# Will this change to a Trainium2 kernel pass its check?

The kernel runs 3 model parts in a row (internlm, longf, tinymoe) on the 8 cores of one Trainium2 chip. It is written with Tile and Bass and kept as a source tree under src/, which a build step joins into one file. The check builds it, runs it in the instruction-level simulator with the race detector on, and compares the outputs with a reference. The source before the change passes.

## The change

~~~diff
--- a/src/schedule.py
+++ b/src/schedule.py
@@ -63,9 +63,10 @@
         def flip_tokens(j):
             tokens2.keep_rows(k, p, self.one, j)
             tokens2.flip_tokens(k, p, self.one, j)
-        def open_links():
-            arrivals = (p.near_mix_all, *p.near_parts, p.mix_all, p.midT_all, p.parts)
-            self.connect([t[:] for t in arrivals] + [p.y_rows[:, :]], 7, "rows")
+        def near_links():
+            self.connect([t[:] for t in (p.near_mix_all, *p.near_parts)], 3, "near")
+        def own_links():
+            self.connect([t[:] for t in (p.mix_all, p.midT_all, p.parts)] + [p.y_rows[:, :]], 4, "own")
         group = attention2.near_group()
         tile = attention2.tile_group
         near_steps = (
@@ -97,7 +98,7 @@
             "X": flip_tokens,
             "P": lambda j: qkv2.project(k, p, j),
             "H": lambda j: qkv2.flip_heads(k, p, j),
-            "Q": open_links,
+            "Q": lambda n: (near_links, own_links, self.output_links)[n](),
             "q": lambda: self.load(loads2.head_loads(k, p, self.pool_core)),
             "b": lambda: self.load(loads2.bias_loads(k, p, self.core)),
             "r": lambda: self.load(loads2.row_loads(k, p)),
@@ -112,6 +113,8 @@
             "u": lambda f: own.lift(k, p, f),
             "d": lambda s: own.lower(k, p, s),
         }
+    def output_links(self):
+        self.connect([self.three.parts[:], self.three.y_all[:]], 2, "output")
     def tinymoe(self):
         k, p = self.k, self.three
         rows = self.two.near_y[:]
@@ -126,7 +129,6 @@
             experts3.lower(k, p, x, hidden[x], self.sums)
         def last():
             output3.partial(k, p, self.sums, rows)
-            self.connect([p.parts[:], p.y_all[:]], 2)
             output3.reduce(k, self.link, p)
         token_steps = (
             lambda: tokens3.flip_tokens(k, p, rows),
--- a/src/score.py
+++ b/src/score.py
@@ -7,15 +7,15 @@
 V3 K4 g0 g1 S4 O2 O3 T4 V4 N
 """
 CROSSING = """
-O0 X0 P0 H0 X1 P1 H1 g2 g3 w0
+O0 X0 P0 H0 X1 P1 H1 O4 Q0 w0
 """
 LONGF = """
-X2 x1 Y0@1 U1@1 P2 H2 a0 n0 O4 Q M B a1 a2 t0 v0 w1
-x2 Y1@2 E2@2 n1 t1 v1 X3 P3 H3
-n2 n3 n4 n5 w2 t2 v2 w3 t3 v3 W o0
-n6 o1 o2 U2 U3 Y2 U4 U0
+X2 x1 Y0@1 U1@1 P2 H2 a0 g2 g3 n0 M B a1 a2 t0 v0
+n1 x2 Y1@2 E2@2 w1 t1 v1
+n2 n3 n4 n5 Q1 X3 P3 H3 w2 w3 t2 v2 t3 v3 W o0
+n6 o1 U2 U3 Y2 U4 U0
 """
 TINYMOE = """
-m0 m1 L0 m2 A0 L1 D0 A1 E3 Y3 u0 u1 u2 d0 d1 d2 d3 d4 d5 o3 L2 D1 A2 o4 E4 Y4 D2 L3 A3 L4 D3 A4 D4 Z
+m0 m1 L0 m2 A0 o2 L1 D0 A1 E3 Y3 u0 u1 u2 d0 d1 d2 d3 d4 d5 o3 D1 L2 A2 o4 E4 Y4 D2 L3 Q2 A3 L4 D3 A4 D4 Z
 """
 
~~~

## Review

Nothing is printed yet. The diff splits open_links in src/schedule.py into near_links (Q0) and own_links (Q1), moves the output connect out of last() into Q2, and gives each of the three connects its own name and count. What do the lines around that hunk show of the step letters, and of who runs before the links are set up?

~~~text
$ cat -n src/schedule.py | sed -n '1,80p'
1	import re
2	from contextlib import ExitStack
3	from src import score
4	from src.common.exchange import exchange
5	from src.common.program import Program
6	from src.internlm import attention as attention1
7	from src.internlm import loads as loads1
8	from src.internlm import output as output1
9	from src.internlm import qkv as qkv1
10	from src.internlm import tokens as tokens1
11	from src.internlm.config import STEPS as STEPS1
12	from src.internlm.config import TILES as TILES1
13	from src.internlm.plan import Plan as Plan1
14	from src.longf import attention as attention2
15	from src.longf import loads as loads2
16	from src.longf import near, own
17	from src.longf import qkv as qkv2
18	from src.longf import tokens as tokens2
19	from src.longf.plan import Plan as Plan2
20	from src.tinymoe import experts as experts3
21	from src.tinymoe import loads as loads3
22	from src.tinymoe import output as output3
23	from src.tinymoe import tokens as tokens3
24	from src.tinymoe.plan import Plan as Plan3
25	QUARTER = STEPS1 // 4
26	class Schedule:
27	    def __init__(self, k):
28	        self.k, self.core, self.pool_core = k, k.nc.sync.partition_id(), k.nc.gpsimd.partition_id()
29	        self.one, self.two, self.three = Plan1(k), Plan2(k), Plan3(k)
30	        self.links = ExitStack()
31	        self.link = self.mark = None
32	        self.steps = self.internlm() | self.longf() | self.tinymoe()
33	    def connect(self, outs, sends, stream=None):
34	        self.links.close()
35	        self.link = self.links.enter_context(exchange(self.k.tc, outs, sends, stream))
36	    def play(self, words):
37	        for word in words.split():
38	            name, numbers, mark = re.fullmatch(r"([A-Za-z])(\d*)(?:@(\d+))?", word).groups()
39	            self.mark = mark and int(mark)
40	            self.steps[name](*map(int, numbers))
41	    def load(self, loads):
42	        self.k.stream.load(loads, self.mark)
43	    def begin(self):
44	        self.load(loads1.first_loads(self.k, self.one))
45	        self.connect([t[:] for t in self.one.mix_all + self.one.y_all], 2 * TILES1)
46	    def internlm(self):
47	        k, p = self.k, self.one
48	        return {
49	            "I": lambda: self.load(loads1.output_loads(k, p)),
50	            "R": lambda i: tokens1.statistics(k, p, i, self.pool_core),
51	            "F": lambda i: tokens1.flip_tokens(k, p, i),
52	            "G": lambda c: tokens1.fold_gain(k, p, c),
53	            "J": lambda i, q: qkv1.project(k, p, i, range(q * QUARTER, (q + 1) * QUARTER)),
54	            "K": lambda i: qkv1.flip_heads(k, p, i),
55	            "S": lambda i: attention1.weigh(k, p, i),
56	            "T": lambda i: attention1.flip_weights(k, p, i),
57	            "V": lambda i: attention1.mix_values(k, self.link, p, i),
58	            "O": lambda i: output1.project_out(k, self.link, p, i),
59	            "U": lambda i: output1.store_output(k, p, i),
60	        }
61	    def longf(self):
62	        k, p = self.k, self.two
63	        def flip_tokens(j):
64	            tokens2.keep_rows(k, p, self.one, j)
65	            tokens2.flip_tokens(k, p, self.one, j)
66	        def open_links():
67	            arrivals = (p.near_mix_all, *p.near_parts, p.mix_all, p.midT_all, p.parts)
68	            self.connect([t[:] for t in arrivals] + [p.y_rows[:, :]], 7, "rows")
69	        group = attention2.near_group()
70	        tile = attention2.tile_group
71	        near_steps = (
72	            lambda: near.begin_projection(k, p, self.one),
73	            lambda: near.end_projection(k, p),
74	            lambda: near.flip_mid(k, p),
75	            lambda: near.lift(k, p),
76	            lambda: near.begin_lower(k, p),
77	            lambda: near.lower(k, self.link, p),
78	            lambda: near.finish(k, p),
79	        )
80	        near_attention = (
~~~

The lines show that connect (33-35) closes the old exchange before it enters a new one, with outs, sends and stream, and that near.lower takes self.link. Line 4 imports exchange from src/common/exchange.py. What does that context do at enter, send and close?

~~~text
$ cat -n src/common/exchange.py | sed -n '1,80p'
1	from contextlib import contextmanager
2	from src.common.types import CHIP
3	class Exchange:
4	    def __init__(self, handle):
5	        self.handle, self.used = handle, 0
6	    def _send(self, out, src, **pattern):
7	        sem = self.handle.sems[self.used]
8	        self.used += 1
9	        got = self.handle.remote_dma_broadcast_einops(out, src, remote_sem=sem, **pattern)
10	        self.handle.wait_inc(sem, got, acquire=[out])
11	    def gather(self, out, src, pattern, **sizes):
12	        self._send(out, src, repeat=pattern, sizes=sizes)
13	    def scatter(self, out, src, pattern, **sizes):
14	        self._send(out, src, rearrange=pattern, sizes=sizes)
15	@contextmanager
16	def exchange(tc, outs, sends, stream=None):
17	    with tc.collective(replica_groups=CHIP, shared_outs=outs, sems=sends, stream=stream) as handle:
18	        yield Exchange(handle)
~~~

Line 35 of src/schedule.py gives the exchange its outs, sends and stream; the text of src/common/exchange.py was asked for just before this. What do the remaining lines of src/schedule.py show of which step sends, and of what B, M, W, w, v, m, o, O, Y and Z call?

~~~text
$ cat -n src/schedule.py | sed -n '80,159p'
80	        near_attention = (
81	            lambda: attention2.weigh(k, p, group),
82	            lambda: attention2.flip_weights(k, p, group),
83	            lambda: (attention2.mix_values(k, p, group, p.near_mix[:]), attention2.gather_near(self.link, p)),
84	        )
85	        own_steps = (
86	            lambda: attention2.scatter_own(self.link, p),
87	            lambda: own.project(k, p),
88	            lambda: own.gather_mid(k, self.link, p),
89	            lambda: own.scatter_parts(self.link, p),
90	            lambda: (own.finish(k, self.link, p), own.store_output(k, p)),
91	        )
92	        return {
93	            "x": lambda n: k.marks.mark(n),
94	            "C": lambda: k.consts.late(),
95	            "N": lambda: near.constants(k, p),
96	            "g": lambda n: near.spread_norm(k, p, n),
97	            "X": flip_tokens,
98	            "P": lambda j: qkv2.project(k, p, j),
99	            "H": lambda j: qkv2.flip_heads(k, p, j),
100	            "Q": open_links,
101	            "q": lambda: self.load(loads2.head_loads(k, p, self.pool_core)),
102	            "b": lambda: self.load(loads2.bias_loads(k, p, self.core)),
103	            "r": lambda: self.load(loads2.row_loads(k, p)),
104	            "B": lambda: self.load(loads2.step_bias_loads(k, p)),
105	            "W": lambda: self.load(loads2.own_loads(k, p, self.core)),
106	            "w": lambda j: attention2.weigh(k, p, tile(j)),
107	            "t": lambda j: attention2.flip_weights(k, p, tile(j)),
108	            "v": lambda j: attention2.mix_values(k, p, tile(j), p.mix[:, j * 128 : (j + 1) * 128]),
109	            "a": lambda n: near_attention[n](),
110	            "n": lambda n: near_steps[n](),
111	            "o": lambda n: own_steps[n](),
112	            "u": lambda f: own.lift(k, p, f),
113	            "d": lambda s: own.lower(k, p, s),
114	        }
115	    def tinymoe(self):
116	        k, p = self.k, self.three
117	        rows = self.two.near_y[:]
118	        sums, hidden = {}, {}
119	        def lift(x):
120	            sums[x] = experts3.lift(k, p, x)
121	        def gate(x):
122	            hidden[x] = experts3.gate(k, p, x, sums[x])
123	        def lower(x):
124	            if x == 0:
125	                self.sums = experts3.output_banks(k)
126	            experts3.lower(k, p, x, hidden[x], self.sums)
127	        def last():
128	            output3.partial(k, p, self.sums, rows)
129	            self.connect([p.parts[:], p.y_all[:]], 2)
130	            output3.reduce(k, self.link, p)
131	        token_steps = (
132	            lambda: tokens3.flip_tokens(k, p, rows),
133	            lambda: tokens3.scales(k, p, rows),
134	            lambda: tokens3.factors(k, p),
135	        )
136	        return {
137	            "M": lambda: self.load(loads3.small_loads(k, p)),
138	            "E": lambda x: self.load(loads3.lift_loads(k, p, x)),
139	            "Y": lambda x: self.load(loads3.lower_loads(k, p, x)),
140	            "m": lambda n: token_steps[n](),
141	            "L": lift,
142	            "A": gate,
143	            "D": lower,
144	            "Z": last,
145	        }
146	def run(tc, ins, outs, stack):
147	    with tc.manual_schedule():
148	        s = Schedule(Program(tc, ins, outs, stack))
149	        s.begin()
150	        for words in (score.INTERNLM, score.CROSSING, score.LONGF, score.TINYMOE):
151	            s.play(words)
152	        s.links.close()
~~~

The exchange takes sems[used] per send and calls wait_inc with acquire of out; each connect opens a tc.collective. In schedule.py a2, n5, o0, o2, o3 and o4 receive self.link, g is near.spread_norm. What does src/longf/near.py write in spread_norm, which order does it expect after g2 g3 moved, and how many sends has lower?

~~~text
$ cat -n src/longf/near.py | sed -n '1,80p'
1	from src.common.consts import MASKED, keep
2	from src.common.evac import copy
3	from src.common.norms import add_parts, layer_norm
4	from src.common.pe import chain, cut, flip
5	from src.common.types import ALU, BF16, F32, FN, P
6	from src.longf.config import EPS, HIDDEN_STEPS, NEAR, NEAR_PARTS, NORMS, ROW_DOWN, ROW_NORMS, ROW_O, ROWS, STEPS, WIDTH, WINDOW, WORKERS
7	from src.longf.tokens import rows_of
8	COLUMNS = (slice(0, NEAR_PARTS[0]), slice(NEAR_PARTS[0], WIDTH))
9	BANKS = [NEAR, 2 * NEAR_PARTS[0]]
10	def constants(k, plan):
11	    nc = k.nc
12	    for n, pick in enumerate(plan.picks):
13	        nc.gpsimd.memset(pick[:], 1.0)
14	        keep(nc, pick[:], -2, ALU.is_equal, n * P - 1, 1, 0.0)
15	    nc.gpsimd.memset(plan.near_mask[:], 0.0)
16	    keep(nc, plan.near_mask[:], 1, ALU.is_ge, WINDOW - 1, -2, MASKED)
17	    keep(nc, plan.near_mask[:], -1, ALU.is_ge, WINDOW + 1, 2, MASKED)
18	def wide_chain(k, out, pairs, start, stop, banks=COLUMNS):
19	    for columns in banks:
20	        chain(k.nc, out[:, columns], [(lhsT, rhs[:, columns]) for lhsT, rhs in pairs], start=start, stop=stop)
21	def begin_projection(k, plan, before):
22	    out = plan.near_out = k.near.take("near_out", BANKS, F32)
23	    bias = (k.consts.row(ROW_O, ROWS, NEAR), plan.rows[:])
24	    wide_chain(k, out, [bias, *((pick[:], rows_of(before, n)) for n, pick in enumerate(plan.picks))], True, False)
25	def spread_norm(k, plan, n):
26	    out = k.near.take("spread", [P, BANKS[1]], F32)
27	    wide_chain(k, out, [(k.consts.row(ROW_NORMS + n, ROWS, P), plan.rows[:])], True, True)
28	    copy(k.nc, "act" if n % 2 else "dve", plan.norms[:, n, :], out[:, 0:WIDTH])
29	def norm(k, plan, out, z, which):
30	    gain, bias = (plan.norms[:NEAR, NORMS.index(f"{x}_{which}"), :] for x in "gb")
31	    layer_norm(k.nc, out, z, gain, bias, EPS, plan.scratch.take(), plan.near_wide[:], k.consts.half[:])
32	def end_projection(k, plan):
33	    wide_chain(k, plan.near_out, [(plan.near_mix_all[:, r, :], plan.w_o[:, r, :]) for r in range(WORKERS)], False, True)
34	    norm(k, plan, plan.near_mid[:], plan.near_out[:, 0:WIDTH], "a")
35	def flip_mid(k, plan):
36	    bank = k.flips.take("flip", [P, STEPS, NEAR], BF16)
37	    flip(k.nc, bank, cut(plan.near_mid[:]), k.consts.ident)
38	    copy(k.nc, "dve", plan.near_midT[:], bank[:])
39	def lift(k, plan):
40	    bank = k.sums.take("near_hidden", [P, HIDDEN_STEPS, NEAR], F32)
41	    ones = k.consts.ident[0:HIDDEN_STEPS, 0:HIDDEN_STEPS].unsqueeze(2).to_broadcast([HIDDEN_STEPS, HIDDEN_STEPS, NEAR])
42	    k.nc.tensor.matmul(bank[:], lhsT=plan.b_up[:], rhs=ones, start=True, stop=False)
43	    for f in range(HIDDEN_STEPS):
44	        pairs = [(plan.w_up[:, s, f * P : (f + 1) * P], plan.near_midT[:, s, :]) for s in range(STEPS)]
45	        chain(k.nc, bank[:, f, :], pairs, start=False, stop=f == HIDDEN_STEPS - 1)
46	    k.nc.scalar.activation(plan.near_hidden[:], bank[:], FN.Gelu_apprx_tanh)
47	def begin_lower(k, plan):
48	    out = plan.near_down = k.near.take("near_down", BANKS, F32)
49	    bias = (k.consts.row(ROW_DOWN, ROWS, NEAR, k.consts.eighth), plan.rows[:])
50	    wide_chain(k, out, [bias, (k.consts.eighth[:NEAR, :NEAR], plan.near_mid[:])], True, False)
51	def lower(k, link, plan):
52	    pairs = [(plan.near_hidden[:, f, :], plan.w_down[:, f, :]) for f in range(HIDDEN_STEPS)]
53	    for columns, part, parts, engine in zip(COLUMNS, plan.near_part, plan.near_parts, ("act", "dve")):
54	        wide_chain(k, plan.near_down, pairs, False, True, [columns])
55	        copy(k.nc, engine, part[:], plan.near_down[:, columns])
56	        link.gather(parts[:], part[:], "R t c -> S t R c")
57	def finish(k, plan):
58	    for columns, parts in zip(COLUMNS, plan.near_parts):
59	        add_parts(k.nc, plan.near_sum[:, columns], parts[:])
60	    norm(k, plan, plan.near_y[:], plan.near_sum[:], "m")
~~~

The diff moves, among others, g2, g3, O4, w1, w3 and o2 in src/score.py, and the step tables of src/schedule.py name their calls (O at line 58, g, w and o at lines 92-114). What does the score before the change show as the whole order of these letters?

~~~text
$ cat -n src/score.py | sed -n '1,25p'
1	INTERNLM = """
2	R0 F0 G0 R1 I G1 b r E0 J00 J01 F1 J02 J03
3	q J10 J11 K0 J12 S0 J13 F2 T0 R2 E1
4	J20 V0 J21 K1 J22 S1 J23 F3 T1 R3 C
5	J30 V1 J31 K2 J32 S2 J33 F4 T2 R4
6	J40 V2 J41 K3 J42 S3 J43 O1 T3
7	V3 K4 g0 g1 S4 O2 O3 T4 V4 N
8	"""
9	CROSSING = """
10	O0 X0 P0 H0 X1 P1 H1 g2 g3 w0
11	"""
12	LONGF = """
13	X2 x1 Y0@1 U1@1 P2 H2 a0 n0 O4 Q M B a1 a2 t0 v0 w1
14	x2 Y1@2 E2@2 n1 t1 v1 X3 P3 H3
15	n2 n3 n4 n5 w2 t2 v2 w3 t3 v3 W o0
16	n6 o1 o2 U2 U3 Y2 U4 U0
17	"""
18	TINYMOE = """
19	m0 m1 L0 m2 A0 L1 D0 A1 E3 Y3 u0 u1 u2 d0 d1 d2 d3 d4 d5 o3 L2 D1 A2 o4 E4 Y4 D2 L3 A3 L4 D3 A4 D4 Z
20	"""
~~~

Lines 15-18 of src/common/exchange.py hand sends and stream to tc.collective. Which lines of the whole tree send through a link, name a stream, open a pool or mark a point, so that the three counts 3, 4 and 2 can be checked?

~~~text
$ grep -rnE '\.gather\(|\.scatter\(|collective|\.send\(|link\.|_pool\(|marks|partition_broadcast|stack_alloc|add_dep' src
src/tinymoe/output.py:13:    link.scatter(plan.parts[:], plan.part[:], "R t (S c) -> S t R c")
src/tinymoe/output.py:16:    link.gather(plan.y_all[:], plan.total[:], "R t c -> S t R c")
src/schedule.py:93:            "x": lambda n: k.marks.mark(n),
src/internlm/output.py:10:    link.gather(plan.y_all[i][:], y[:], "R t c -> S t R c")
src/internlm/attention.py:34:    link.gather(plan.mix_all[i][:], mix[:], "R e g t -> S e R g t")
src/common/arena.py:13:        self.pool = stack.enter_context(tc.sbuf_pool(name="arena", bufs=1))
src/common/arena.py:14:        self.banks = stack.enter_context(tc.psum_pool(name="banks", bufs=1))
src/common/stream.py:11:    def __init__(self, tc, marks, ring=24, soft=8):
src/common/stream.py:12:        self.tc, self.nc, self.marks, self.count = tc, tc.nc, marks, 0
src/common/stream.py:21:                    self.marks.hold(self.tc, self.tc.active_crit_inst, mark, "loads beside no urgent exchange")
src/common/order.py:4:        self.nc, self.marks = nc, {}
src/common/order.py:6:        self.marks[n] = self.nc.tensor.nop()
src/common/order.py:9:        tc.add_manual_dep(instruction, self.marks[n].ins.name, info, reason=reason)
src/common/exchange.py:17:    with tc.collective(replica_groups=CHIP, shared_outs=outs, sems=sends, stream=stream) as handle:
src/common/program.py:11:        self.marks = Marks(self.nc)
src/common/program.py:12:        self.stream = Stream(tc, self.marks)
src/longf/near.py:56:        link.gather(parts[:], part[:], "R t c -> S t R c")
src/longf/own.py:24:    link.gather(plan.midT_all[:], plan.midT[:], "R p s t -> S p R s t")
src/longf/own.py:38:    link.scatter(plan.parts[:], plan.part[:].rearrange("p r s t -> p r (s t)"), "R p S c -> S p R c")
src/longf/own.py:46:    link.gather(plan.y_rows[:, :], plan.y[:], "R (h t) c -> S (R t) (h c)", h=2)
src/longf/attention.py:55:    link.gather(plan.near_mix_all[:], plan.near_mix[:], "R e t -> S e R t")
src/longf/attention.py:57:    link.scatter(plan.mix_all[:], plan.mix[:], "R e (S t) -> S e R t")
~~~

The longf and tinymoe sends number 1 + 2 = 3 (attention.py 55, near.py 56 for two parts), 4 (57, own.py 24, 38, 46) and 2, as the diff says. Hazards open: k.near banks (near.py 22, 26, 48), memory of arrivals now shared earlier or later, semaphores of streams, rows read by moved g2 g3. Which banks does src/common/program.py give near, sums and flips?

~~~text
$ cat -n src/common/program.py | sed -n '1,50p'
1	from src.common.arena import END, SMALL, Area, Arena, Banks
2	from src.common.consts import Consts
3	from src.common.order import Marks
4	from src.common.stream import Stream
5	CONSTANTS_END = SMALL + 1088
6	class Program:
7	    def __init__(self, tc, ins, outs, stack):
8	        self.tc, self.nc, self.ins, self.outs = tc, tc.nc, ins, outs
9	        self.arena = Arena(tc, stack)
10	        self.consts = Consts(self.nc, Area(self.arena, SMALL, CONSTANTS_END))
11	        self.marks = Marks(self.nc)
12	        self.stream = Stream(tc, self.marks)
13	        self.flips = Banks(self.arena, [0, 1])
14	        self.pairs = Banks(self.arena, [2, 3])
15	        self.wide = Banks(self.arena, [2, 3, 4, 5], width=2)
16	        self.turns = Banks(self.arena, [5, 4])
17	        self.mixes = Banks(self.arena, [5])
18	        self.heads = Banks(self.arena, [6])
19	        self.outputs = Banks(self.arena, [7])
20	        self.near = Banks(self.arena, [2, 3], width=2)
21	        self.scores = Banks(self.arena, [4, 5])
22	        self.sums = Banks(self.arena, [6, 7])
23	        self.lifts = Banks(self.arena, [2, 3, 4, 5])
24	    def area(self, start=CONSTANTS_END, end=END):
25	        return Area(self.arena, start, end)
~~~

near.py lines 22, 26 and 48 take banks from k.near; the program file was asked for just before this. Which takes from near, sums, flips or any other ring exist in src/, and in which steps, so that a bank held over a moved step shows?

~~~text
$ grep -rnE '\.take\(|Banks|Ring|\.near\b|\.banks\b' src
src/tinymoe/tokens.py:7:    bank = k.flips.take("flip", [P, SOURCE_STEPS, TOKENS], BF16)
src/tinymoe/tokens.py:22:    root = k.sums.take("root", [P, TOKENS], F32)
src/tinymoe/tokens.py:25:    factor = k.sums.take("factor", [P, EXPERTS, TOKENS], F32)
src/tinymoe/experts.py:7:        bank = k.lifts.take("lift", [P, HIDDEN_STEPS, TOKENS], F32)
src/tinymoe/experts.py:14:    gated, lifted, hidden = plan.gated.take(), plan.lifted.take(), plan.hidden.take()
src/tinymoe/plan.py:22:        self.hT = s.take("hT", [P, STEPS, TOKENS], BF16, "moe-moe2")
src/tinymoe/plan.py:23:        self.mean_square = s.take("mean_square3", [TOKENS, 1], F32, "moe-moe2")
src/tinymoe/plan.py:24:        self.scale = s.take("scale3", [TOKENS, 1], F32, "moe-moe2")
src/tinymoe/plan.py:25:        self.high = s.take("high", [TOKENS, 1], BF16, "moe-moe2")
src/tinymoe/plan.py:26:        self.low = s.take("low", [TOKENS, 1], F32, "moe-moe2")
src/tinymoe/plan.py:27:        self.scales = s.take("scales", [TOKENS, 2, TOKENS], BF16, "moe-moe2")
src/tinymoe/plan.py:28:        self.root = s.take("root3", [P, TOKENS], F32, "moe-moe2")
src/tinymoe/plan.py:29:        self.factor = s.take("factor", [P, EXPERTS, TOKENS], F32, "moe-moe2")
src/tinymoe/plan.py:33:        self.junk = s.take("junk3", [TOKENS, WIDTH // 2], BF16, "moe-moe2")
src/tinymoe/plan.py:35:        self.gain = s.take("gain3", [P, STEPS // 2, 2], BF16, "attn2-moe2")
src/tinymoe/plan.py:36:        self.gates = s.take("gates", [TOKENS, EXPERTS], BF16, "attn2-moe2")
src/tinymoe/plan.py:38:        self.part = s.take("part3", [TOKENS, WIDTH], F32, "out")
src/tinymoe/plan.py:39:        self.parts = s.take("parts3", [TOKENS, CORES, COLUMNS], F32, "out")
src/tinymoe/plan.py:40:        self.total = s.take("total3", [TOKENS, COLUMNS], BF16, "out")
src/tinymoe/plan.py:41:        self.y_all = s.take("y3_all", [TOKENS, CORES, COLUMNS], BF16, "out")
src/internlm/tokens.py:16:    mean_square(k.nc, plan.mean_square[:, one], plan.x[i][:], WIDTH, plan.junk.take()[:])
src/internlm/tokens.py:20:    xT = plan.flipped[i] = plan.xT.take()
src/internlm/tokens.py:23:        bank = k.flips.take("flip", [P, HALF, P], BF16)
src/internlm/output.py:5:    out = k.outputs.take("proj", [P, COLUMNS], F32)
src/internlm/output.py:8:    y = plan.y.take()
src/internlm/plan.py:1:from src.common.arena import A, C, D, Ring
src/internlm/plan.py:17:        self.xT = Ring(a, "xT", [P, STEPS, P], BF16, D, 2, "attn1")
src/internlm/plan.py:20:        self.y = Ring(a, "y", [P, COLUMNS], BF16, D, 3, "proj1-attn2")
src/internlm/plan.py:23:        self.junk = Ring(a, "junk", [P, WIDTH], BF16, A + 24_576, 1, "load")
src/internlm/plan.py:25:        self.gain = s.take("gain", [P, STEPS], BF16, "load-attn1")
src/internlm/plan.py:26:        self.cos = s.take("cos", [P, TILES, HEAD // 2], BF16, "load-attn1")
src/internlm/plan.py:27:        self.sin = s.take("sin", [P, TILES, HEAD // 2], BF16, "load-attn1")
src/internlm/plan.py:28:        self.root = s.take("root", [P, TILES], F32, "load-attn1")
src/internlm/plan.py:29:        self.mean_square = s.take("mean_square", [P, TILES], F32, "load-attn1")
src/internlm/plan.py:33:        self.qkT = s.take("qkT", [P, TILES, TURNED, P], BF16, "attn1")
src/internlm/plan.py:34:        self.v = s.take("v", [P, TILES, HEAD], BF16, "attn1")
src/internlm/attention.py:9:    out = ring.take("score", [P, i + 1, P], F32)
src/internlm/attention.py:18:    tiles = plan.weighted[i] = [plan.weights.take() for _ in range(QUERIES)]
src/internlm/attention.py:20:    softmax(k.nc, flat, scores, SCALE, plan.small.take()[:])
src/internlm/attention.py:23:    turned = plan.weightsT.take()
(128 lines in all)
~~~

The arrivals of the two new exchanges are near_mix_all, near_parts, mix_all, midT_all, parts and y_rows (diff of src/schedule.py). How does lib/concourse define collective: what does entering and leaving with a stream do with semaphores and shared outs?

~~~text
$ grep -rnE 'def collective|shared_outs|class .*Collective|def wait_inc|stream=|stream:' lib/concourse
(library or docs, not printed)
~~~

Lines 14-23 of src/common/program.py give near the pair of banks 2 and 3, shared with pairs, wide and lifts; the cut lists of takes and of collective do not show the longf and the library parts. Program takes Area, Arena and Banks from src/common/arena.py: how is memory placed there, and what do names such as "moe-moe2" and "out" order?

~~~text
$ cat -n src/common/arena.py | sed -n '1,80p'
1	from math import prod
2	from src.common.types import BYTES
3	SLOT = 36_864
4	A, B, C, D = (n * SLOT for n in range(4))
5	SMALL = 4 * SLOT
6	END = 212_800
7	BANK = 2048
8	PHASES = ("load", "attn1", "proj1", "attn2", "crit2", "ffn2", "moe", "moe2", "out")
9	def size_of(shape, dtype):
10	    return -(-prod(shape[1:]) * BYTES[dtype] // 32) * 32
11	class Arena:
12	    def __init__(self, tc, stack):
13	        self.pool = stack.enter_context(tc.sbuf_pool(name="arena", bufs=1))
14	        self.banks = stack.enter_context(tc.psum_pool(name="banks", bufs=1))
15	        self.spots = []
16	        self.count = 0
17	    def fresh(self, name):
18	        self.count += 1
19	        return f"{name}_{self.count}"
20	    def claim(self, name, at, size, life):
21	        first, last = (PHASES.index(x) for x in (life.split("-") * 2)[:2])
22	        assert at % 32 == 0 and at + size <= END, (name, at, size)
23	        for other, lo, hi, since, until in self.spots:
24	            clash = at < hi and lo < at + size and first <= until and since <= last
25	            assert not clash, f"{name} and {other} share bytes"
26	        self.spots.append((name, at, at + size, first, last))
27	    def put(self, name, shape, dtype, at):
28	        label = self.fresh(name)
29	        return self.pool.tile(list(shape), dtype, name=label, tag=label, offset=at)
30	    def sbuf(self, name, shape, dtype, at, life):
31	        self.claim(name, at, size_of(shape, dtype), life)
32	        return self.put(name, shape, dtype, at)
33	    def psum(self, name, shape, dtype, bank):
34	        assert bank + -(-prod(shape[1:]) * BYTES[dtype] // BANK) <= 8, name
35	        label = self.fresh(name)
36	        return self.banks.tile(list(shape), dtype, name=label, tag=label, offset=bank * BANK)
37	class Area:
38	    def __init__(self, arena, start, end):
39	        self.arena, self.at, self.end = arena, start, end
40	    def _room(self, name, shape, dtype, count=1):
41	        at = self.at
42	        self.at += size_of(shape, dtype) * count
43	        assert self.at <= self.end, f"{name} ends at {self.at}, past {self.end}"
44	        return at
45	    def take(self, name, shape, dtype, life):
46	        return self.arena.sbuf(name, shape, dtype, self._room(name, shape, dtype), life)
47	    def ring(self, name, shape, dtype, count, life):
48	        return Ring(self.arena, name, shape, dtype, self._room(name, shape, dtype, count), count, life)
49	class Banks:
50	    def __init__(self, arena, banks, width=1):
51	        self.arena, self.places, self.turn = arena, banks[::width], 0
52	    def take(self, name, shape, dtype):
53	        bank = self.places[self.turn % len(self.places)]
54	        self.turn += 1
55	        return self.arena.psum(name, shape, dtype, bank)
56	class Ring:
57	    def __init__(self, arena, name, shape, dtype, at, count, life):
58	        self.arena, self.name, self.shape, self.dtype, self.at, self.count, self.turn = arena, name, list(shape), dtype, at, count, 0
59	        self.size = size_of(shape, dtype)
60	        arena.claim(name, at, self.size * count, life)
61	    def take(self):
62	        at = self.at + self.size * (self.turn % self.count)
63	        self.turn += 1
64	        return self.arena.put(self.name, self.shape, self.dtype, at)
~~~

Line 24 of src/common/arena.py lets tiles share bytes when their phases do not overlap, and rings reuse slots without a check against the score. X3, P3, H3 now follow n2-n5, and w3 precedes t2. In the longf plan (imported at schedule.py 19), what bytes and phases have tiles read by X, P, H, the arrivals and the weights ring?

~~~text
$ cat -n src/longf/plan.py | sed -n '1,80p'
1	from src.common.arena import D, Ring
2	from src.common.memory import BIASES, EARLY, GATHERED, LATE, WEIGHTS2, WORK, WORK_END, X_OWN, Y_ALL
3	from src.common.types import BF16, CORES, F32, P
4	from src.longf.config import HALF, HEADS, HIDDEN_STEPS, NEAR, NEAR_PARTS, NEAR_TILES, NORMS, OWN, QKV, ROWS, STEPS, TILES, TOKENS, WIDTH
5	class Plan:
6	    def __init__(self, k):
7	        a = k.arena
8	        s = k.area(WEIGHTS2, X_OWN)
9	        self.w_qkv = s.take("w2_qkv", [P, STEPS, QKV], BF16, "load-attn2")
10	        self.w_o = s.take("w2_o", [P, STEPS, WIDTH], BF16, "load-ffn2")
11	        self.w_up = s.take("w2_up", [P, STEPS, HIDDEN_STEPS * P], BF16, "load-ffn2")
12	        self.w_down = s.take("w2_down", [P, HIDDEN_STEPS, WIDTH], BF16, "load-ffn2")
13	        s = k.area(BIASES, WORK)
14	        self.rows = s.take("rows", [ROWS, WIDTH], BF16, "load-ffn2")
15	        self.b_up = s.take("b_up", [HIDDEN_STEPS, P], BF16, "load-ffn2")
16	        self._attention(k)
17	        self._near(k)
18	        self._own(k)
19	    def _attention(self, k):
20	        s = k.area(WORK, WORK_END)
21	        self.xT = s.ring("x2T", [P, STEPS, P], BF16, 2, "attn2")
22	        self.qkv = s.take("qkv2", [P, TILES, QKV], BF16, "attn2-crit2")
23	        self.qkT = s.take("qk2T", [P, 2, TOKENS], BF16, "attn2-crit2")
24	        self.small = s.ring("small2", [P, 4, HEADS], F32, 4, "attn2-crit2")
25	        self.mix = s.take("mix2", [P, TOKENS], BF16, "attn2-ffn2")
26	        self.near_mix = s.take("near_mix", [P, NEAR], BF16, "attn2-crit2")
27	        self.near_mix_all = s.take("near_mix_all", [P, CORES, NEAR], BF16, "attn2-crit2")
28	        self.mix_all = s.take("mix2_all", [P, CORES, OWN], BF16, "attn2-ffn2")
29	        self.near_mask = s.take("near_mask", [NEAR, NEAR_TILES * P], BF16, "attn2-crit2")
30	        self.picks = [s.take("pick", [P, NEAR], BF16, "attn2-crit2") for _ in range(2)]
31	        self.near_hidden = s.take("near_hidden", [P, HIDDEN_STEPS, NEAR], BF16, "crit2")
32	        self.weighted, self.flipped = {}, {}
33	    def _near(self, k):
34	        s = k.area(EARLY, LATE)
35	        self.weights = s.ring("weights2", [P, 3, P], BF16, 4, "attn2-crit2")
36	        self.weightsT = s.ring("weights2T", [P, 3, P], BF16, 4, "attn2-crit2")
37	        self.near_wide = s.take("near_wide", [NEAR, WIDTH], BF16, "crit2")
38	        self.near_mid = s.take("near_mid", [NEAR, WIDTH], BF16, "crit2")
39	        self.near_midT = s.take("near_midT", [P, STEPS, NEAR], BF16, "crit2")
40	        self.near_part = [s.take("near_part", [NEAR, width], BF16, "crit2") for width in NEAR_PARTS]
41	        s = k.area(D + 1536, GATHERED)
42	        self.norms = s.take("norms", [P, len(NORMS), WIDTH], BF16, "attn2-ffn2")
43	        s = k.area(GATHERED, GATHERED + 12_288)
44	        self.near_parts = [s.take("near_parts", [NEAR, CORES, width], BF16, "attn2-crit2") for width in NEAR_PARTS]
45	        s = k.area(Y_ALL, Y_ALL + 4096)
46	        self.near_sum = s.take("near_sum", [NEAR, WIDTH], F32, "crit2")
47	        s = k.area(WORK_END - 1760, WORK_END)
48	        self.near_y = s.take("near_y", [NEAR, WIDTH], BF16, "crit2-out")
49	        self.scratch = s.ring("scratch2", [P, 24], F32, 2, "crit2-ffn2")
50	    def _own(self, k):
51	        s = k.area(Y_ALL + 12_288, BIASES)
52	        self.part = s.take("part2", [P, CORES, STEPS, OWN], BF16, "ffn2")
53	        self.mid = s.take("mid2", [P, HALF], BF16, "ffn2")
54	        self.midT = s.take("mid2T", [P, STEPS, OWN], BF16, "ffn2")
55	        s = k.area(X_OWN, Y_ALL)
56	        self.sum = s.take("sum2", [P, HALF], F32, "ffn2")
57	        self.total = s.take("total2", [P, STEPS, OWN], BF16, "ffn2")
58	        s = k.area(GATHERED, GATHERED + 12_288)
59	        self.hidden = s.take("hidden2", [P, HIDDEN_STEPS, TOKENS], BF16, "ffn2")
60	        self.wide = s.take("wide2", [P, HALF], BF16, "ffn2")
61	        self.y = s.take("y2", [P, HALF], BF16, "ffn2")
62	        s = k.area(GATHERED + 12_288, GATHERED + 20_480)
63	        self.midT_all = s.take("mid2T_all", [P, CORES, STEPS, OWN], BF16, "attn2-ffn2")
64	        self.x_own = s.take("x2_own", [P, HALF], BF16, "attn2-ffn2")
65	        self.biases = s.take("biases", [P, HIDDEN_STEPS + STEPS], BF16, "attn2-ffn2")
66	        self.eighth = s.take("b_down_eighth", [P, STEPS], F32, "attn2-ffn2")
67	        s = k.area(D + 28_672, D + 36_864)
68	        self.parts = s.take("parts2", [P, CORES, STEPS * OWN], BF16, "attn2-ffn2")
69	        self.x_rows = k.nc.dram_tensor("x2_rows", [TOKENS, WIDTH], BF16)
70	        self.y_rows = k.nc.dram_tensor("y2_rows", [TOKENS, WIDTH], BF16)
~~~

The longf plan was asked for just before this; src/schedule.py lines 80-84 and 106-109 give a, w, t and v to src/longf/attention.py. Which ring slot and bank does each take, and does w3 before t2 take back what tile 2 still needs?

~~~text
$ cat -n src/longf/attention.py | sed -n '1,60p'
1	from dataclasses import dataclass
2	from src.common.evac import copy
3	from src.common.pe import chain, flip
4	from src.common.softmax import softmax
5	from src.common.types import BF16, F32, P
6	from src.longf.config import HEAD, HEADS, NEAR, NEAR_TILES, SCALE, TILES
7	@dataclass(frozen=True)
8	class Group:
9	    queries: slice
10	    count: int
11	    keys: range
12	def near_group():
13	    return Group(slice(1, 2 * NEAR, 2), NEAR, range(NEAR_TILES))
14	def tile_group(j):
15	    return Group(slice(j * P, (j + 1) * P), P, range(max(0, j - 1), min(TILES, j + 2)))
16	def masks(k, plan, group):
17	    if group.count == NEAR:
18	        return [(0, plan.near_mask)]
19	    own = group.queries.start // P
20	    return [(n * P, k.consts.since if key < own else k.consts.upto) for n, key in enumerate(group.keys) if key != own]
21	def score(k, plan, group, h):
22	    width = len(group.keys) * P
23	    out = k.scores.take("score2", [group.count, width], F32)
24	    mine = slice(h * HEAD, (h + 1) * HEAD)
25	    keys = plan.qkT[mine, 1, group.keys[0] * P : (group.keys[-1] + 1) * P]
26	    k.nc.tensor.matmul(out[:], lhsT=plan.qkT[mine, 0, group.queries], rhs=keys, start=True, stop=False)
27	    adds = masks(k, plan, group)
28	    for last, (at, mask) in enumerate(adds, 1):
29	        pair = (k.consts.ident[: group.count, : group.count], mask[:])
30	        chain(k.nc, out[:, at : at + mask.shape[-1]], [pair], start=False, stop=last == len(adds))
31	    return out
32	def weigh(k, plan, group):
33	    scores = [score(k, plan, group, h)[:] for h in range(HEADS)]
34	    tiles = plan.weighted[group] = [plan.weights.take() for _ in range(HEADS)]
35	    flat = [t[: group.count].rearrange("t j r -> t (j r)")[:, : len(group.keys) * P] for t in tiles]
36	    softmax(k.nc, flat, scores, SCALE, plan.small.take()[: group.count])
37	def flip_weights(k, plan, group):
38	    turned = []
39	    for h, engine in enumerate(("dve", "act")):
40	        bank = k.flips.take("flip", [P, len(group.keys), group.count], BF16)
41	        weights = plan.weighted[group][h]
42	        flip(k.nc, bank, [weights[: group.count, n, :] for n in range(len(group.keys))], k.consts.ident)
43	        turned.append(plan.weightsT.take())
44	        copy(k.nc, engine, turned[h][:, : len(group.keys), : group.count], bank[:])
45	    plan.weighted[group] = turned
46	def mix_values(k, plan, group, out):
47	    sums = k.sums.take("mix2", [P, group.count], F32)
48	    for h in range(HEADS):
49	        at = 2 * HEADS * HEAD + h * HEAD
50	        turned = plan.weighted[group][h]
51	        pairs = [(plan.qkv[:, key, at : at + HEAD], turned[:, n, : group.count]) for n, key in enumerate(group.keys)]
52	        chain(k.nc, sums[h * HEAD : (h + 1) * HEAD, :], pairs)
53	    copy(k.nc, "act", out, sums[:])
54	def gather_near(link, plan):
55	    link.gather(plan.near_mix_all[:], plan.near_mix[:], "R e t -> S e R t")
56	def scatter_own(link, plan):
57	    link.scatter(plan.mix_all[:], plan.mix[:], "R e (S t) -> S e R t")
~~~

The plan and attention.py answered: the weights ring has 4 slots and weigh takes one per head; in the score P3 H3 stay ahead of w2. Not shown: src/tinymoe/plan.py line 37, src/longf/own.py around o2, HEADS, and the library's handling of entry, close and stream; these stay open. Near banks, send counts and arrival phases show no fault. Does the check bear this out?

## Verdict

1. The change splits the 7-send exchange into near and own, opens near before w0, own after n5 and output after L3, and moves g2, g3, O4, w1, n1, w3, X3 P3 H3, o2 and D1.
2. Counts: near sends 1 (attention.py 55) plus 2 (near.py 53-56), own sends 4 (attention.py 57, own.py 24, 38, 46), output 2 (output.py 13, 16). All match; each send takes its own semaphore (exchange.py 7-10).
3. Banks 2 and 3: g2 g3 come before n0 takes near_out in the score, and X3 P3 H3 move from before n2 to after n5. No near chain is interrupted by g.
4. Weights: the ring has 4 slots (longf/plan.py 35). With likely two heads, w2 and w3 fill it before t2 without reuse. H3 precedes w2, whose keys reach tile 3.
5. Arrivals: the longf arrivals near_mix_all, near_parts, mix_all, midT_all and parts are claimed from attn2 (plan.py 27, 28, 44, 63, 68). O4 precedes Q0, n5 precedes Q1, o4 precedes Q2, so each send finds its exchange open. n6 reads near_parts after the close, under the acquire of exchange.py 10.
6. Open: whether parts3 or y3_all share bytes with moe2 tiles used after Q2 (the largest risk), whether Y2 or moe tiles lie over mid2 before o2, which attn2 bytes n2-n5 overwrite before X3, and what the library does per stream. No line read makes one fire, so passing is likely.

Forecast: passes.

## The check

~~~text
tile_stack_internlm_longf_tinymoe.py: 36 modules, 1132 lines
Relative error of output 0 in the simulator: 3.731e-03
Relative error of output 1 in the simulator: 7.224e-03
Relative error of output 2 in the simulator: 8.281e-03
1 passed
~~~

## What the pass rests on

The changed kernel passed, so the open points did not fire. The choice now weighed is the place of Q1 after n5: near.lower sends near_parts over whichever link is open. Where in lib/concourse/tile.py are shared_outs, sems and stream of a collective checked and a send tested against them?

~~~text
$ grep -rnE 'shared_outs|def collective|def wait_inc|def remote_dma_broadcast_einops' lib/concourse/tile.py
(library or docs, not printed)
~~~

Lines 980-981 of lib/concourse/tile.py assert that a broadcast's target belongs to the declared outputs of its own collective. In the changed kernel n5 sends near_parts and Q1 then replaces the link. Does putting Q1 before n5 turn the pass into a refusal at that assertion?

The change rests on Q1 standing after n5. Step n5 runs near.lower with self.link and gathers both near_parts (src/longf/near.py 53-56). The near exchange declares those tiles, while the own exchange declares mix_all, midT_all, parts and y_rows. Before the change one exchange declared all of them, so no link change stood among the longf sends. With Q1 ahead of n5, connect closes near and the gather goes to the own link, where the assertion at tile.py 980 should stop the build.

~~~diff
--- a/src/score.py
+++ b/src/score.py
@@ -12,7 +12,7 @@
 LONGF = """
 X2 x1 Y0@1 U1@1 P2 H2 a0 g2 g3 n0 M B a1 a2 t0 v0
 n1 x2 Y1@2 E2@2 w1 t1 v1
-n2 n3 n4 n5 Q1 X3 P3 H3 w2 w3 t2 v2 t3 v3 W o0
+n2 n3 n4 Q1 n5 X3 P3 H3 w2 w3 t2 v2 t3 v3 W o0
 n6 o1 U2 U3 Y2 U4 U0
 """
 TINYMOE = """
~~~

Refused: the build raises an AssertionError in remote_dma_broadcast_einops, called from near.lower, saying that a near_parts tile is not a declared shared_outs AP. No core runs.

~~~text
tile_stack_internlm_longf_tinymoe.py: 36 modules, 1132 lines
src/main.py:11: in tile_stack_internlm_longf_tinymoe_kernel
src/schedule.py:153: in schedule__run
src/schedule.py:40: in play
src/schedule.py:111: in <lambda>
src/schedule.py:78: in <lambda>
src/longf/near.py:56: in longf_near__lower
src/common/exchange.py:12: in gather
src/common/exchange.py:9: in _send
E   AssertionError: tc.collective: near_parts_59_173 is not a declared shared_outs AP
1 failed
~~~

## Why

In src/score.py the changed kernel opens near (Q0) after O4, own (Q1) after n5 and output (Q2) after o4. Each longf or tinymoe send therefore meets a link whose declared outputs include its target, and the counts 3, 4 and 2 equal the sends. This kernel passed. With Q1 moved before n5, the build stopped at the gather in src/longf/near.py line 56, because a near_parts tile was not a declared output. That run bears out this one order; the runs do not isolate why the other moves, such as g2, g3, X3 or o2, or the earlier Q2, passed. In these runs, the version whose sends each stood under a link declaring their target held, as in the source before the change, and the one that sent near_parts under the own link failed.

Read before the verdict: src/schedule.py:1-80, src/common/exchange.py:1-80, src/schedule.py:80-159, src/longf/near.py:1-80, src/score.py:1-25, src/common/program.py:1-50, src/common/arena.py:1-80, src/longf/plan.py:1-80, src/longf/attention.py:1-60.
